# Will this change to a Trainium2 kernel pass its check?

The kernel runs 3 model parts in a row (fnetb, mingru, cerebras) on the 8 cores of one Trainium2 chip. It is written with Tile and Bass and kept as a source tree under src/, which a build step joins into one file. The check builds it, runs it in the instruction-level simulator with the race detector on, and compares the outputs with a reference. The source before the change passes.

## The change

~~~diff
--- a/src/common/columns.py
+++ b/src/common/columns.py
@@ -1,33 +1,39 @@
 from concourse import mybir
+from src.common import ring
 from src.common.arena import BF, F32
 from src.common.tick import wait
 A = mybir.AluOpType
-PLAN = {"cols": ("const", 1024, (128, 112), F32), "vecs": ("const", 1472, (112, 128), BF)}
+PLAN = {"cols": ("const", 1024, (128, 112), F32), "vecs0": ("const", 1472, (24, 128), BF), "vecs1": ("const", 1728, (84, 128), BF)}
 class Columns:
     def __init__(self, core):
-        self.core, self.rows, self.first, self.n = core, [], {}, 0
-    def list(self, names):
+        self.core, self.first, self.n = core, {}, 0
+        self.groups = []
+    def list(self, tick, names):
+        rows, start = [], self.n
         for name in names:
             source = self.core.ins[name]
             self.first[name] = self.n
-            self.rows.append((self.n, source))
+            rows.append((self.n - start, source))
             self.n += source.shape[0] // 128
-    def loads(self):
-        return [lambda at=at, source=source: self.load(at, source) for at, source in self.rows]
-    def load(self, at, source):
-        c, vecs = self.core, self.core.mem["vecs"]
+        self.groups.append((tick, start, rows))
+    def loads(self, group):
+        tick, _, rows = self.groups[group]
+        return [lambda at=at, source=source: self.load(tick, self.core.mem[f"vecs{group}"], at, source) for at, source in rows]
+    def load(self, tick, vecs, at, source):
         n = source.shape[0] // 128
-        c.small.by(c.SP.dma_start(out=vecs[at : at + n, :], in_=source.rearrange("(r p) -> r p", p=128)), 16)
-        c.holds(c.small, vecs)
-    def build(self):
-        c, mem, n = self.core, self.core.mem, self.n
-        wait(c.PE, *c.small.now)
-        v = c.pe.by(c.PE.matmul(c.bank[7][:, 0:n], lhsT=mem["vecs"][0:n, :], rhs=mem["ident"][0:n, 0:n], start=True, stop=True))
+        tick.by(self.core.SP.dma_start(out=vecs[at : at + n, :], in_=source.rearrange("(r p) -> r p", p=128)), 16)
+        self.core.holds(tick, vecs)
+    def build(self, group):
+        c, mem, (tick, start, rows) = self.core, self.core.mem, self.groups[group]
+        vecs, n = mem[f"vecs{group}"], rows[-1][0] + rows[-1][1].shape[0] // 128
+        bank = ring.take(c, 7)
+        wait(c.PE, *tick.now)
+        v = c.pe.by(c.PE.matmul(bank[:, 0:n], lhsT=vecs[0:n, :], rhs=mem["ident"][0:n, 0:n], start=True, stop=True))
         wait(c.DVE, c.pe, v)
-        c.dve.by(c.DVE.tensor_copy(mem["cols"][:, 0:n], c.bank[7][:, 0:n]))
-        c.evacuated[7] = [c.dve.now]
-        c.holds(c.pe, mem["vecs"], mem["ident"], c.bank[7])
-        c.holds(c.dve, mem["cols"], c.bank[7])
+        c.dve.by(c.DVE.tensor_copy(mem["cols"][:, start : start + n], bank[:, 0:n]))
+        ring.done(c, 7, c.dve)
+        c.holds(c.pe, vecs, mem["ident"], bank)
+        c.holds(c.dve, mem["cols"])
     def col(self, name, i):
         j = self.first[name] + i
         return self.core.mem["cols"][:, j : j + 1]
--- a/src/common/consts.py
+++ b/src/common/consts.py
@@ -18,7 +18,7 @@
     c.holds(c.dve, *c.names("ident32", "ident", "ones"))
 def row(core, name):
     return core.ins[name].rearrange("(o d) -> o d", o=1)
-def put(core, name, vector):
-    core.late.by(core.SP.dma_start(out=core.mem[name][:], in_=row(core, vector)), 16)
-    core.holds(core.late, core.mem[name])
+def put(core, tick, name, vector):
+    tick.by(core.SP.dma_start(out=core.mem[name][:], in_=row(core, vector)), 16)
+    core.holds(tick, core.mem[name])
 
--- a/src/common/core.py
+++ b/src/common/core.py
@@ -9,16 +9,16 @@
         nc = tc.nc
         self.PE, self.ACT, self.DVE, self.POOL, self.SP = nc.tensor, nc.scalar, nc.vector, nc.gpsimd, nc.sync
         self.pe, self.act, self.dve, self.pool = (Tick(tc, n) for n in ("pe", "act", "dve", "pool"))
-        self.first, self.small, self.late = (Tick(tc, n) for n in ("first", "small", "late"))
+        self.first, self.early, self.small, self.late = (Tick(tc, n) for n in ("first", "early", "small", "late"))
         self.table = [Tick(tc, f"table{i}") for i in range(7)]
         self.mem = Arena(nc)
         self.bank = self.mem.banks
         self.columns = Columns(self)
         self.stream = Stream(self)
         self.links = Links(self)
-        self.listed = [self.pe, self.act, self.dve, self.pool, self.first, self.small, self.late]
+        self.listed = [self.pe, self.act, self.dve, self.pool, self.first, self.early, self.small, self.late]
         self.listed += self.table + self.stream.ticks
-        self.together = [self.first, self.small, self.late, *self.table]
+        self.together = [self.first, self.early, self.small, self.late, *self.table]
         self.free = {}
         self.marks = {}
         self.evacuated = [[] for _ in range(8)]
--- a/src/common/stream.py
+++ b/src/common/stream.py
@@ -77,7 +77,8 @@
         loads, last = [self.by_name[name] for name in names], {}
         for load in loads:
             assert load.tensor is not None, f"{load.name} has not been issued: its place is still taken"
-            last.update({tick.name: (tick, n) for tick, n in load.landed})
+            for tick, n in load.landed:
+                last[tick.name] = max(last.get(tick.name, (tick, 0)), (tick, n), key=lambda pair: pair[1])
         waits(self.core.PE, last.values())
         return [load.tensor for load in loads] if len(names) > 1 else loads[0].tensor
     def free(self, *names):
--- a/src/fnetb/down.py
+++ b/src/fnetb/down.py
@@ -2,6 +2,7 @@
 def product(core, s, xt, ready):
     c, mem = core, core.mem
     w = c.stream.use(*(f"fdown{k}" for k in range(6)))
+    wait(c.PE, *c.spread)
     at, counts = slice(128 * s, 128 * s + 128), []
     mm = lambda o, lhsT, rhs, **flags: c.PE.matmul(o, lhsT=lhsT, rhs=rhs, skip_group_check=True, **flags)
     for h in (0, 1):
@@ -12,7 +13,7 @@
         if s == 0:
             for i in range(3):
                 mm(out[:, 128 * i : 128 * i + 128], xt[:, 0, 3 * h + i, :], mem["ident"][:], start=False, stop=False)
-            wait(c.PE, *c.late.now)
+            wait(c.PE, *c.early.now)
             ins = mm(out, mem["ones"][:], mem["down_bias"][:, columns], start=False, stop=True)
         counts.append(c.pe.by(ins))
     c.holds(c.pe, mem["hidden"], c.bank[2 * s], c.bank[2 * s + 1])
--- a/src/fnetb/finish.py
+++ b/src/fnetb/finish.py
@@ -8,7 +8,6 @@
     c, st, V, counts = core, core.mem["stat"], core.DVE, []
     wide, keep, gain, bias = c.names("wide", "keep", "gain_rows", "bias_rows")
     wait(V, c.dve, counted)
-    wait(V, *c.spread)
     for h, bank in enumerate(norm.halves(c)):
         at = slice(384 * h, 384 * h + 384)
         v = c.dve.by(V.scalar_tensor_tensor(wide[:, at], bank, st[:, 0:1], gain[:, at], op0=A.subtract, op1=A.mult))
--- a/src/fnetb/tables.py
+++ b/src/fnetb/tables.py
@@ -1,5 +1,4 @@
 from concourse import bass
-from src.common import ring
 from src.common.tick import wait
 def load(core):
     c, mem, ins = core, core.mem, core.ins
@@ -24,15 +23,15 @@
     c.holds(c.table[6], x_rows)
 def spread_rows(core):
     c, mem = core, core.mem
-    wait(c.PE, *c.late.now)
+    wait(c.PE, *c.early.now)
     for i, name in enumerate(("gain", "bias")):
         for h in (0, 1):
-            bank, at = ring.take(c, 4 + 2 * i + h), slice(384 * h, 384 * h + 384)
+            bank, at = c.bank[2 * i + h], slice(384 * h, 384 * h + 384)
             v = c.pe.by(c.PE.matmul(bank[:, 0:384], lhsT=mem["ones"][:], rhs=mem[f"{name}_row"][:, at], start=True, stop=True))
-            wait(c.ACT, c.pe, v)
-            c.act.by(c.ACT.copy(mem[f"{name}_rows"][:, at], bank[:, 0:384]))
-            ring.done(c, 4 + 2 * i + h, c.act)
-    c.holds(c.pe, *c.names("ones", "gain_row", "bias_row"), *c.bank[4:8])
-    c.holds(c.act, *c.names("gain_rows", "bias_rows"))
-    c.spread = c.act.now
+            wait(c.DVE, c.pe, v)
+            c.dve.by(c.DVE.tensor_copy(mem[f"{name}_rows"][:, at], bank[:, 0:384]))
+            c.holds(c.dve, bank)
+    c.holds(c.pe, *c.names("ones", "gain_row", "bias_row"), *c.bank[0:4])
+    c.holds(c.dve, *c.names("gain_rows", "bias_rows"))
+    c.spread = c.dve.now
 
--- a/src/fnetb/up.py
+++ b/src/fnetb/up.py
@@ -4,10 +4,12 @@
 from src.common.tick import wait, waits
 from src.fnetb.config import UP_BIAS
 GELU = mybir.ActivationFunctionType.Gelu_apprx_tanh
-def up(core, xt, ready):
+def up(core, xt, ready, between):
     c, hidden, done = core, core.mem["hidden"], ([], [])
     w = c.stream.use(*(f"fup{k}" for k in range(6)))
     for slot in (0, 1):
+        if slot:
+            between()
         waits(c.PE, ready[slot])
         for n in range(3):
             i = 4 + (3 * slot + n) % 4
--- a/src/plan.py
+++ b/src/plan.py
@@ -9,19 +9,21 @@
 def place(core):
     for table in (consts.PLAN, columns.PLAN, shared.PLAN, fnetb.TENSORS, mingru.TENSORS, cerebras.TENSORS):
         core.mem.plan(table)
-    core.columns.list(fnetb_config.COLUMNS + mingru_config.COLUMNS + cerebras_config.COLUMNS)
+    core.columns.list(core.early, fnetb_config.COLUMNS)
+    core.columns.list(core.small, mingru_config.COLUMNS + cerebras_config.COLUMNS)
 def stream(core):
     ins, values = core.ins, core.mem["values"]
     keys = lambda first, last: cerebras.keys(ins, first, last)
     early = lambda a, b: cerebras.values(ins, values, a, b, "values, first half")
     later = lambda a, b: cerebras.values(ins, values, a, b, "values, second half")
-    vectors = (("gain_row", "fnetb_g_b0"), ("bias_row", "fnetb_b_b0"), ("down_bias", "fnetb_b_m0down"), ("out_bias", "mingru_b_o"))
-    vectors += (("v_bias", "cerebras_b_v"), ("o_bias", "cerebras_b_o"), ("end_bias", "cerebras_b_down"))
-    small = core.columns.loads() + [lambda v=v: consts.put(core, *v) for v in vectors]
+    first = (("gain_row", "fnetb_g_b0"), ("bias_row", "fnetb_b_b0"), ("down_bias", "fnetb_b_m0down"))
+    last = (("out_bias", "mingru_b_o"), ("v_bias", "cerebras_b_v"), ("o_bias", "cerebras_b_o"), ("end_bias", "cerebras_b_down"))
+    early_rows = core.columns.loads(0) + [lambda v=v: consts.put(core, core.early, *v) for v in first]
+    small = core.columns.loads(1) + [lambda v=v: consts.put(core, core.late, *v) for v in last]
     tables, up, down, gates, sides = fnetb.tables(ins), fnetb.up(ins), fnetb.down(ins), mingru.gates(ins), mingru.sides(ins)
     gated, gated_down, heads, dense = mingru.up(ins), mingru.down(ins), cerebras.heads(ins), cerebras.dense(ins)
-    rows = [*tables, lambda: load_rows(core), *small[:3], *up[:1], *small[3:7], *up[1:2], *small[7:11], *up[2:3], *small[11:16], *up[3:4], *small[16:], *up[4:]]
-    rows += [*down, *keys(0, 4), *gates, *sides, *early(0, 3), *keys(4, 10), *early(3, 8), *keys(10, 13), *gated, *gated_down]
+    rows = [*early_rows, *tables, lambda: load_rows(core), *up, *down[:4], *small[:5], *down[4:5], *small[5:10], *down[5:], *small[10:], *keys(0, 4)]
+    rows += [*gates, *sides, *early(0, 3), *keys(4, 10), *early(3, 8), *keys(10, 13), *gated, *gated_down]
     rows += [*keys(13, 16), *heads[:4], *later(8, 16), *heads[4:6], ("rows",), *heads[6:], *dense]
     core.stream.list(rows)
 
--- a/src/schedule.py
+++ b/src/schedule.py
@@ -47,17 +47,17 @@
     ready = tokens.evacuate(c)
     sums.send(c, 0, columns.product(c, 1, ready))
     columns.product(c, 0, ready)
-    c.columns.build()
-    gates.biases(c)
+    c.columns.build(0)
     preload(c, F.Gelu_apprx_tanh)
     summed = sums.receive(c, 0)
-    tables.spread_rows(c)
     c.stream.pump()
     xt = c.mem["xt0"]
     ready = turn_over(c, 0, summed, fnetb.EPS, True, xt, fnetb.GAIN, fnetb.BIAS, idle=16)
-    hid = up.up(c, xt, ready)
+    hid = up.up(c, xt, ready, lambda: tables.spread_rows(c))
     c.stream.pump()
     sums.send(c, 1, down.product(c, 1, xt, hid[1]))
+    c.columns.build(1)
+    gates.biases(c)
     down.product(c, 0, xt, hid[0])
 def turn_over(c, e, ready, eps, centred, xt, gain, bias=None, keep=None, flips="", idle=0):
     pieces = norm.halves(c)
~~~

## Review

The diff moves columns.build, gates.biases and spread_rows inside src/schedule.py and changes spread_rows to banks 0 to 3 with DVE copies. This look at src/schedule.py asks which steps stand before and after up.up, where spread_rows now stands between the two slots.

~~~text
$ cat -n src/schedule.py | sed -n '1,80p'
1	from concourse import mybir
2	from src import plan
3	from src.cerebras import dense, finish as last, heads, intake, mix, out as output, prepare, scores, weights, widen
4	from src.cerebras.keys import BANKS, Keys
5	from src.common import consts, norm, sums
6	from src.common.arena import BF
7	from src.common.core import Core
8	from src.common.flip import flip
9	from src.common.ready import preload, spare, warm
10	from src.common.tick import wait, waits
11	from src.fnetb import angles, columns, config as fnetb, down, finish, tables, tokens, up
12	from src.mingru import carry, config as mingru, gates, out, scan, sides, trail, up as gated
13	F = mybir.ActivationFunctionType
14	def run(tc, ins, outs):
15	    c = Core(tc, ins, outs)
16	    plan.place(c)
17	    plan.stream(c)
18	    c.turned, c.keys, c.pairs, c.scanned = [], Keys(c), 0, [0, 0]
19	    gathers = [c.nc.dram_tensor(f"gather{i}", list(out.shape), BF) for i, out in enumerate(outs)]
20	    with c.section("all layers"):
21	        fnet_layer(c)
22	        gates_part(c, gathers[0])
23	        gated_part(c)
24	        attention(c, hand_over(c), gathers)
25	        dense_part(c, gathers)
26	    for target, gathered in zip(outs, gathers):
27	        store(c, target[:, :], gathered[:, :])
28	def store(c, out, source):
29	    for arm in c.tc.SwitchCoreId([mybir.EngineType.SP], n=128):
30	        if arm.logical % 8 == 0:
31	            c.SP.dma_start(out=out, in_=source, max_dma_last_dim=1536)
32	def fnet_layer(c):
33	    consts.load(c)
34	    tables.load(c)
35	    c.stream.pump()
36	    consts.build(c)
37	    c.rank = c.DVE.partition_id()
38	    warm(c, 36)
39	    c.links.greet(c.table[1].now)
40	    spare(c)
41	    angles.turn(c, 0)
42	    angles.turn(c, 1)
43	    for k in range(8):
44	        if k + 2 < 8:
45	            angles.turn(c, k + 2)
46	        tokens.add(c, k)
47	    ready = tokens.evacuate(c)
48	    sums.send(c, 0, columns.product(c, 1, ready))
49	    columns.product(c, 0, ready)
50	    c.columns.build()
51	    gates.biases(c)
52	    preload(c, F.Gelu_apprx_tanh)
53	    summed = sums.receive(c, 0)
54	    tables.spread_rows(c)
55	    c.stream.pump()
56	    xt = c.mem["xt0"]
57	    ready = turn_over(c, 0, summed, fnetb.EPS, True, xt, fnetb.GAIN, fnetb.BIAS, idle=16)
58	    hid = up.up(c, xt, ready)
59	    c.stream.pump()
60	    sums.send(c, 1, down.product(c, 1, xt, hid[1]))
61	    down.product(c, 0, xt, hid[0])
62	def turn_over(c, e, ready, eps, centred, xt, gain, bias=None, keep=None, flips="", idle=0):
63	    pieces = norm.halves(c)
64	    v = norm.stats(c, pieces, eps, centred, ready, keep)
65	    c.keys.flip(flips)
66	    warm(c, idle)
67	    flipped = flip(c, xt, norm.scale(c, pieces, centred, v), gain, bias)
68	    warm(c, 12)
69	    return sums.share(c, e, xt, flipped)
70	def gates_part(c, gather):
71	    mem = c.mem
72	    summed = sums.receive(c, 1)
73	    c.stream.pump()
74	    c.keys.flip("aaaa")
75	    v = norm.stats(c, norm.halves(c), fnetb.EPS, True, summed)
76	    kept = finish.rows(c, v)
77	    c.keys.flip("aaaa")
78	    v = finish.mean_square(c, kept, mingru.EPS)
79	    pieces = [mem["keep"][:, 384 * h : 384 * h + 384] for h in (0, 1)]
80	    wait(c.ACT, c.dve, kept[1])
~~~

src/schedule.py lines 57-69 showed turn_over (norm.halves, norm.scale, flip, sums.share) ahead of up.up, and down.product after it; the waits stand in other files. The change now writes banks 0 to 3 between the slots of up.up, so this grep asks which code in src/ uses the banks, ring.take, evacuated and halves.

~~~text
$ grep -rnE 'bank\[|banks|ring\.|evacuated|def halves|def take|def done|\.spread' src
src/schedule.py:54:    tables.spread_rows(c)
src/common/sums.py:8:            ins = c.PE.matmul(c.bank[2 * s + h][:, 0:384], lhsT=lhsT, rhs=rhs(h), start=i == 0, stop=i == len(terms) - 1)
src/common/sums.py:10:    c.holds(c.pe, c.bank[2 * s], c.bank[2 * s + 1])
src/common/sums.py:15:    a = c.act.by(c.ACT.copy(out[:, 0:384], c.bank[2 * s][:, 0:384]))
src/common/sums.py:17:    d = c.dve.by(c.DVE.tensor_copy(out[:, 384:768], c.bank[2 * s + 1][:, 0:384]))
src/common/sums.py:18:    c.holds(c.act, out, c.bank[2 * s])
src/common/sums.py:19:    c.holds(c.dve, out, c.bank[2 * s + 1])
src/common/sums.py:34:        ins = c.PE.matmul(c.bank[h][:, 0:384], lhsT=c.mem["ident"][:], rhs=came[:, 384 * h : 384 * h + 384], start=False, stop=True, skip_group_check=True)
src/common/sums.py:36:    c.holds(c.pe, came, c.mem["ident"], c.bank[0], c.bank[1])
src/common/flip.py:19:            ins = c.PE.matmul(c.bank[h][:, 128 * i : 128 * i + 128], lhsT=rows[:, at : at + 128], rhs=ident[:], start=True, stop=True)
src/common/flip.py:27:            ins = gained(c, h, xt[:, 0, j, :], c.bank[h][:, 128 * i : 128 * i + 128], c.columns.col(gain, j), c.columns.col(bias, j) if bias else None)
src/common/flip.py:29:        c.holds(tick, xt, c.bank[h], c.mem["cols"])
src/common/norm.py:6:def halves(core):
src/common/norm.py:7:    return [core.bank[h][:, 0:384] for h in (0, 1)]
src/common/arena.py:9:        self.banks = [nc.alloc_psum_tensor(f"bank{i}", [128, 512], F32) for i in range(8)]
src/common/core.py:15:        self.bank = self.mem.banks
src/common/core.py:24:        self.evacuated = [[] for _ in range(8)]
src/common/columns.py:25:        v = c.pe.by(c.PE.matmul(c.bank[7][:, 0:n], lhsT=mem["vecs"][0:n, :], rhs=mem["ident"][0:n, 0:n], start=True, stop=True))
src/common/columns.py:27:        c.dve.by(c.DVE.tensor_copy(mem["cols"][:, 0:n], c.bank[7][:, 0:n]))
src/common/columns.py:28:        c.evacuated[7] = [c.dve.now]
src/common/columns.py:29:        c.holds(c.pe, mem["vecs"], mem["ident"], c.bank[7])
src/common/columns.py:30:        c.holds(c.dve, mem["cols"], c.bank[7])
src/common/ring.py:2:def take(core, i):
src/common/ring.py:3:    waits(core.PE, core.evacuated[i])
src/common/ring.py:4:    return core.bank[i]
src/common/ring.py:5:def done(core, i, tick):
src/common/ring.py:6:    core.evacuated[i] = [tick.now]
src/common/ring.py:7:    core.holds(tick, core.bank[i])
src/common/ready.py:3:    ident, out = core.mem["ident"][:], ring.take(core, i)[:, 0:128]
src/fnetb/down.py:8:        out, columns = c.bank[2 * s + h][:, 0:384], slice(384 * h, 384 * h + 384)
src/fnetb/down.py:18:    c.holds(c.pe, mem["hidden"], c.bank[2 * s], c.bank[2 * s + 1])
src/fnetb/tokens.py:10:        ins = c.PE.matmul(c.bank[4 + j][:], lhsT=lhsT, rhs=mem["angles"][:, k, :], start=k == 0, stop=k == 7)
src/fnetb/tokens.py:16:        bank = c.bank[4 + j]
src/fnetb/tokens.py:19:            c.DVE.tensor_copy(out[:, j, 0:256], bank[:, 0:256])
src/fnetb/tokens.py:20:            c.dve.by(c.DVE.tensor_scalar(out[:, j, 256:512], bank[:, 256:512], -1.0, None, op0=mybir.AluOpType.mult))
src/fnetb/tokens.py:23:            c.ACT.copy(out[:, j, 0:256], bank[:, 0:256])
src/fnetb/tokens.py:24:            c.act.by(c.ACT.activation(out[:, j, 256:512], bank[:, 256:512], COPY, scale=-1.0))
src/fnetb/tokens.py:26:        c.evacuated[4 + j] = [tick.now]
src/fnetb/tokens.py:28:    c.holds(c.pe, *c.names("x_cols", "angles"), *c.bank[0:7])
src/fnetb/angles.py:3:    c, mem, bank = core, core.mem, core.bank[k % 4]
(137 lines in all)
~~~

The grep stopped at 40 of 137 lines, so its list is incomplete; src/common/flip.py lines 19 and 27 and src/common/sums.py lines 8-36 use banks 0 to 3. Hazards: bank 0 or 1 overwritten by spread_rows before flip has read it, bank 2 or 3 against the sends, the columns, early and late counts, and the vecs bytes. This read asks which engines read bank 0 and 1 in flip.

~~~text
$ cat -n src/common/flip.py | sed -n '1,40p'
1	from concourse import mybir
2	from src.common.tick import wait
3	A = mybir.AluOpType
4	IDENTITY = mybir.ActivationFunctionType.Identity
5	def gained(core, act, out, piece, gain, bias):
6	    if act:
7	        return core.ACT.activation(out, piece, IDENTITY, bias=bias if bias is not None else 0.0, scale=gain)
8	    if bias is None:
9	        return core.DVE.tensor_scalar(out, piece, gain, None, op0=A.mult)
10	    return core.DVE.tensor_scalar(out, piece, gain, bias, op0=A.mult, op1=A.add)
11	def flip(core, xt, counts, gain, bias=None):
12	    c, rows, ident = core, core.mem["rows"], core.mem["ident"]
13	    wait(c.PE, c.dve, counts[0])
14	    wait(c.PE, c.act, counts[1])
15	    flipped = []
16	    for h in (0, 1):
17	        for i in range(3):
18	            at = 128 * (3 * h + i)
19	            ins = c.PE.matmul(c.bank[h][:, 128 * i : 128 * i + 128], lhsT=rows[:, at : at + 128], rhs=ident[:], start=True, stop=True)
20	        flipped.append(c.pe.by(ins))
21	    c.holds(c.pe, rows, ident)
22	    for h, eng, tick in ((0, c.DVE, c.dve), (1, c.ACT, c.act)):
23	        wait(eng, c.pe, flipped[h])
24	        wait(eng, *c.links.lent.now)
25	        for i in range(3):
26	            j = 3 * h + i
27	            ins = gained(c, h, xt[:, 0, j, :], c.bank[h][:, 128 * i : 128 * i + 128], c.columns.col(gain, j), c.columns.col(bias, j) if bias else None)
28	        tick.by(ins)
29	        c.holds(tick, xt, c.bank[h], c.mem["cols"])
30	    return [c.dve.now, c.act.now]
~~~

The same grep pointed to src/common/sums.py lines 8-36, where banks 0 to 3 are written and evacuated. This read asks what receive and share wait on, which ready list slot 0 and slot 1 of up.up carry, and who last reads banks 2 and 3 before spread_rows writes them.

~~~text
$ cat -n src/common/sums.py | sed -n '1,60p'
1	from src.common.tick import wait
2	def product(core, s, terms):
3	    c, counts = core, []
4	    for h in (0, 1):
5	        for i, (lhsT, rhs, ready) in enumerate(terms):
6	            if ready:
7	                wait(c.PE, *ready)
8	            ins = c.PE.matmul(c.bank[2 * s + h][:, 0:384], lhsT=lhsT, rhs=rhs(h), start=i == 0, stop=i == len(terms) - 1)
9	        counts.append(c.pe.by(ins))
10	    c.holds(c.pe, c.bank[2 * s], c.bank[2 * s + 1])
11	    return counts
12	def copy(core, s, out, counts):
13	    c = core
14	    wait(c.ACT, c.pe, counts[0])
15	    a = c.act.by(c.ACT.copy(out[:, 0:384], c.bank[2 * s][:, 0:384]))
16	    wait(c.DVE, c.pe, counts[1])
17	    d = c.dve.by(c.DVE.tensor_copy(out[:, 384:768], c.bank[2 * s + 1][:, 0:384]))
18	    c.holds(c.act, out, c.bank[2 * s])
19	    c.holds(c.dve, out, c.bank[2 * s + 1])
20	    return a, d
21	def send(core, e, counts):
22	    c, out, into = core, core.mem["send"], core.mem[f"recv{e}"]
23	    for eng in (c.ACT, c.DVE):
24	        wait(eng, *c.links.sent.now)
25	    a, d = copy(c, 1, out, counts)
26	    wait(c.POOL, c.act, a)
27	    wait(c.POOL, c.dve, d)
28	    c.links.to_pair(c.links.pair[e], c.links.sent, into[:], out[:])
29	    c.holds(c.pool, into, out)
30	def receive(core, e):
31	    c, counts, came = core, [], core.mem[f"recv{e}"]
32	    wait(c.PE, *c.links.pair[e].now)
33	    for h in (0, 1):
34	        ins = c.PE.matmul(c.bank[h][:, 0:384], lhsT=c.mem["ident"][:], rhs=came[:, 384 * h : 384 * h + 384], start=False, stop=True, skip_group_check=True)
35	        counts.append((c.pe, c.pe.by(ins)))
36	    c.holds(c.pe, came, c.mem["ident"], c.bank[0], c.bank[1])
37	    return counts
38	def share(core, e, xt, ready):
39	    c = core
40	    for tick, n in ready:
41	        wait(c.POOL, tick, n)
42	    c.links.to_pair(c.links.shared[e], c.links.lent, xt[:, 1], xt[:, 0])
43	    c.holds(c.pool, xt)
44	    return [ready, [c.links.shared[e].now]]
~~~

sums.py lines 44 and 39-41 show that slot 0 of share carries both flipped counts, DVE and ACT, which flip.py line 30 takes after the reads of banks 0 and 1. The diff also moves the small loads after pieces of down in the row list. This read of src/common/stream.py asks when a row is issued, where pump stops, and what it waits on.

~~~text
$ cat -n src/common/stream.py | sed -n '1,80p'
1	from src.common.arena import REGION
2	from src.common.tick import Tick, wait, waits
3	UNIT, UNITS, DEPTH = 1536, REGION["ring"][1] // 1536, 5
4	RUN = 512
5	PART = 2048
6	def cut(out, source):
7	    shape = out.shape
8	    n, d = (1, shape[1]) if len(shape) == 2 else shape[1:]
9	    run = RUN if 2 * d > 2 * RUN else None
10	    if len(shape) == 2:
11	        k = -(-2 * d // PART)
12	        return [(out[:, i * d // k : (i + 1) * d // k], source[:, i * d // k : (i + 1) * d // k], run) for i in range(k)]
13	    if run:
14	        return [(out[:, i, :], source[:, i, :], run) for i in range(n)]
15	    step = -(-n // -(-2 * n * d // PART))
16	    return [(out[:, i : min(i + step, n), :], source[:, i : min(i + step, n), :], None) for i in range(0, n, step)]
17	class Load:
18	    def __init__(self, name, source, shape, units, at):
19	        self.name, self.source, self.shape, self.units, self.at = name, source, shape, units, at
20	        self.tensor, self.landed, self.freed = None, [], None
21	class Stream:
22	    def __init__(self, core):
23	        self.core, self.ticks = core, [Tick(core.tc, f"load{i}") for i in range(DEPTH)]
24	        self.rows, self.loads, self.by_name, self.next, self.head, self.issued, self.flown = [], [], {}, 0, 0, 0, 0
25	        self.placed = []
26	    def list(self, rows):
27	        for row in rows:
28	            if callable(row) or len(row) != 4:
29	                self.rows.append(row)
30	                continue
31	            name, source, shape, units = row
32	            if self.head % UNITS + units > UNITS:
33	                self.head += UNITS - self.head % UNITS
34	            load = Load(name, source, shape, units, self.head)
35	            self.head += units
36	            self.rows.append(load)
37	            self.loads.append(load)
38	            self.by_name[name] = load
39	    def pump(self):
40	        while self.next < len(self.rows) and self.write(self.rows[self.next]):
41	            self.next += 1
42	    def write(self, row):
43	        c = self.core
44	        if isinstance(row, Load):
45	            return self.ring_load(row)
46	        if callable(row):
47	            row()
48	            return True
49	        if len(row) == 1:
50	            if row[0] in c.marks:
51	                wait(c.SP, *c.marks[row[0]])
52	            return row[0] in c.marks
53	        if row[4] not in c.free:
54	            return False
55	        self.placed += self.fly(row[3], row[1], row[2], c.free[row[4]])
56	        return True
57	    def fly(self, out, source, tensor, free):
58	        c, raised = self.core, []
59	        for to, piece, run in cut(out, source):
60	            tick = self.ticks[self.flown % DEPTH]
61	            self.flown += 1
62	            wait(c.SP, *tick.now)
63	            waits(c.SP, free)
64	            raised.append((tick, tick.by(c.SP.dma_start(out=to, in_=piece, max_dma_last_dim=run), 16)))
65	            c.holds(tick, tensor)
66	        return raised
67	    def ring_load(self, load):
68	        c, i = self.core, self.issued
69	        over = [x for x in self.loads[:i] if x.at < load.at + load.units - UNITS and x.at + x.units > load.at - UNITS]
70	        if any(x.freed is None for x in over):
71	            return False
72	        load.tensor = c.mem.place(load.name, "ring", load.at % UNITS * UNIT, load.shape)
73	        load.landed = self.fly(load.tensor[:], load.source, load.tensor, [(c.pe, max(x.freed for x in over))] if over else [])
74	        self.issued += 1
75	        return True
76	    def use(self, *names):
77	        loads, last = [self.by_name[name] for name in names], {}
78	        for load in loads:
79	            assert load.tensor is not None, f"{load.name} has not been issued: its place is still taken"
80	            last.update({tick.name: (tick, n) for tick, n in load.landed})
~~~

stream.py lines 39-56 and 67-75 show that pump runs callables at once and stops at a ring load whose older overlap is not freed. The diff splits vecs at 1472 into 1472 and 1728, loads gain_row, bias_row and down_bias first, and writes gain_rows later. This grep asks which tiles src/ places at which region and byte.

~~~text
$ grep -rnE '\("[a-z]+", [0-9]+, ?\(|REGION *=|_row|vecs|"const"' src
src/schedule.py:54:    tables.spread_rows(c)
src/common/arena.py:3:REGION = {"const": (0, 7168), "keys": (7168, 49152), "values": (56320, 49152), "ring": (105472, 67584), "act": (173056, 39744)}
src/common/shared.py:3:    "xt0": ("act", 0, (128, 2, 6, 128), BF), "xt1": ("act", 3072, (128, 2, 6, 128), BF), "hidden": ("act", 6144, (128, 12, 256), BF),
src/common/shared.py:4:    "send": ("act", 12288, (128, 768), BF), "rows": ("act", 13824, (128, 768), BF), "keep": ("act", 15360, (128, 768), BF),
src/common/shared.py:6:    "stat": ("act", 39424, (128, 8), F32), "raw": ("act", 39456, (128, 12), F32), "spare": ("act", 39520, (128, 8), F32),
src/common/shared.py:7:    "square_sums": ("act", 39552, (128, 2), F32),
src/common/consts.py:5:    "ident32": ("const", 0, (128, 128), F32), "ident": ("const", 512, (128, 128), BF), "ones": ("const", 1984, (1, 128), BF), "hello": ("const", 2240, (16, 16), BF),
src/common/columns.py:5:PLAN = {"cols": ("const", 1024, (128, 112), F32), "vecs": ("const", 1472, (112, 128), BF)}
src/common/columns.py:18:        c, vecs = self.core, self.core.mem["vecs"]
src/common/columns.py:20:        c.small.by(c.SP.dma_start(out=vecs[at : at + n, :], in_=source.rearrange("(r p) -> r p", p=128)), 16)
src/common/columns.py:21:        c.holds(c.small, vecs)
src/common/columns.py:25:        v = c.pe.by(c.PE.matmul(c.bank[7][:, 0:n], lhsT=mem["vecs"][0:n, :], rhs=mem["ident"][0:n, 0:n], start=True, stop=True))
src/common/columns.py:29:        c.holds(c.pe, mem["vecs"], mem["ident"], c.bank[7])
src/fnetb/tables.py:21:def load_rows(core):
src/fnetb/tables.py:22:    c, x_rows = core, core.mem["x_rows"]
src/fnetb/tables.py:23:    c.table[6].by(c.SP.dma_start(out=x_rows[:], in_=c.ins["fnetb_x"][bass.ds(c.rank_on_sp * 128, 128), :]), 16)
src/fnetb/tables.py:24:    c.holds(c.table[6], x_rows)
src/fnetb/tables.py:25:def spread_rows(core):
src/fnetb/tables.py:31:            v = c.pe.by(c.PE.matmul(bank[:, 0:384], lhsT=mem["ones"][:], rhs=mem[f"{name}_row"][:, at], start=True, stop=True))
src/fnetb/tables.py:33:            c.act.by(c.ACT.copy(mem[f"{name}_rows"][:, at], bank[:, 0:384]))
src/fnetb/tables.py:35:    c.holds(c.pe, *c.names("ones", "gain_row", "bias_row"), *c.bank[4:8])
src/fnetb/tables.py:36:    c.holds(c.act, *c.names("gain_rows", "bias_rows"))
src/fnetb/plan.py:4:    "cos_t": ("values", 0, (128, 2, 1024), BF), "sin_t": ("values", 4096, (128, 2, 1024), BF), "x_cols": ("values", 8192, (128, 8, 384), BF),
src/fnetb/plan.py:5:    "angles": ("values", 14336, (128, 8, 512), BF), "x_rows": ("values", LATER, (128, 768), BF), "mixed": ("values", LATER + 3072, (128, 3, 512), BF),
src/fnetb/plan.py:6:    "gain_rows": ("values", LATER + 6144, (128, 768), BF), "bias_rows": ("values", LATER + 7680, (128, 768), BF),
src/fnetb/plan.py:7:    "wide": ("values", LATER + 9216, (128, 768), F32), "gain_row": ("act", 23040, (1, 768), BF), "bias_row": ("act", 24576, (1, 768), BF),
src/fnetb/plan.py:8:    "down_bias": ("const", 2304, (1, 768), BF),
src/fnetb/columns.py:13:        terms.append((mem["ident"][:], lambda h: mem["x_rows"][:, 384 * h : 384 * h + 384], c.table[6].now))
src/fnetb/columns.py:18:        c.holds(c.pe, mem["x_rows"], mem["ident"])
src/fnetb/finish.py:9:    wide, keep, gain, bias = c.names("wide", "keep", "gain_rows", "bias_rows")
src/plan.py:6:from src.fnetb.tables import load_rows
src/plan.py:18:    vectors = (("gain_row", "fnetb_g_b0"), ("bias_row", "fnetb_b_b0"), ("down_bias", "fnetb_b_m0down"), ("out_bias", "mingru_b_o"))
src/plan.py:23:    rows = [*tables, lambda: load_rows(core), *small[:3], *up[:1], *small[3:7], *up[1:2], *small[7:11], *up[2:3], *small[11:16], *up[3:4], *small[16:], *up[4:]]
src/mingru/plan.py:9:    "carry": ("values", LATER + 23264, (128, 2, 6), F32), "step_t": ("act", 35680, (12, 128), F32), "steps_t": ("act", 31584, (12, 8, 128), F32), "opened": ("act", 3072, (128, 2, 256), BF),
src/mingru/plan.py:10:    "forget_bias": ("const", 5376, (128, 12), F32), "out_bias": ("const", 3840, (1, 768), BF),
src/cerebras/widen.py:7:    c, mem, x, rows = core, core.mem, core.mem["all_x"], core.mem["wide_rows"]
src/cerebras/widen.py:27:            ins = c.PE.matmul(c.bank[j][:, 128 * i : 128 * i + 128], lhsT=mem["wide_rows"][:, at : at + 128], rhs=mem["ident"][:], start=True, stop=True)
src/cerebras/widen.py:37:    c.holds(c.pe, *c.names("wide_rows", "ident"), *c.bank[0:4])
src/cerebras/plan.py:3:    "v_bias": ("const", 5440, (1, 384), BF), "o_bias": ("const", 6208, (1, 192), BF), "ones32": ("const", 6592, (128, 1), F32),
src/cerebras/plan.py:4:    "quarter": ("const", 6624, (128, 192), BF),
(50 lines in all)
~~~

src/common/consts.py line 5 puts ones at const 1984, so vecs1 at 1728 with 128 BF values of 2 bytes ends at 1984; src/fnetb/plan.py lines 6-8 put gain_row at act 23040, gain_rows at LATER + 6144, down_bias at const 2304. This grep asks which other tiles lie at those bytes, and what LATER is.

~~~text
$ grep -rnE '"(act|values|const|keys)", |LATER =|late\.now|small\.now|\.late|\.small' src
src/common/core.py:11:        self.pe, self.act, self.dve, self.pool = (Tick(tc, n) for n in ("pe", "act", "dve", "pool"))
src/common/core.py:12:        self.first, self.small, self.late = (Tick(tc, n) for n in ("first", "small", "late"))
src/common/core.py:19:        self.listed = [self.pe, self.act, self.dve, self.pool, self.first, self.small, self.late]
src/common/core.py:21:        self.together = [self.first, self.small, self.late, *self.table]
src/common/shared.py:3:    "xt0": ("act", 0, (128, 2, 6, 128), BF), "xt1": ("act", 3072, (128, 2, 6, 128), BF), "hidden": ("act", 6144, (128, 12, 256), BF),
src/common/shared.py:4:    "send": ("act", 12288, (128, 768), BF), "rows": ("act", 13824, (128, 768), BF), "keep": ("act", 15360, (128, 768), BF),
src/common/shared.py:5:    **{f"recv{e}": ("act", 16896 + 1536 * e, (128, 768), BF) for e in range(4)},
src/common/shared.py:6:    "stat": ("act", 39424, (128, 8), F32), "raw": ("act", 39456, (128, 12), F32), "spare": ("act", 39520, (128, 8), F32),
src/common/shared.py:7:    "square_sums": ("act", 39552, (128, 2), F32),
src/common/consts.py:5:    "ident32": ("const", 0, (128, 128), F32), "ident": ("const", 512, (128, 128), BF), "ones": ("const", 1984, (1, 128), BF), "hello": ("const", 2240, (16, 16), BF),
src/common/consts.py:22:    core.late.by(core.SP.dma_start(out=core.mem[name][:], in_=row(core, vector)), 16)
src/common/consts.py:23:    core.holds(core.late, core.mem[name])
src/common/columns.py:5:PLAN = {"cols": ("const", 1024, (128, 112), F32), "vecs": ("const", 1472, (112, 128), BF)}
src/common/columns.py:20:        c.small.by(c.SP.dma_start(out=vecs[at : at + n, :], in_=source.rearrange("(r p) -> r p", p=128)), 16)
src/common/columns.py:21:        c.holds(c.small, vecs)
src/common/columns.py:24:        wait(c.PE, *c.small.now)
src/fnetb/down.py:15:            wait(c.PE, *c.late.now)
src/fnetb/tables.py:27:    wait(c.PE, *c.late.now)
src/fnetb/plan.py:2:LATER = 24576
src/fnetb/plan.py:4:    "cos_t": ("values", 0, (128, 2, 1024), BF), "sin_t": ("values", 4096, (128, 2, 1024), BF), "x_cols": ("values", 8192, (128, 8, 384), BF),
src/fnetb/plan.py:5:    "angles": ("values", 14336, (128, 8, 512), BF), "x_rows": ("values", LATER, (128, 768), BF), "mixed": ("values", LATER + 3072, (128, 3, 512), BF),
src/fnetb/plan.py:6:    "gain_rows": ("values", LATER + 6144, (128, 768), BF), "bias_rows": ("values", LATER + 7680, (128, 768), BF),
src/fnetb/plan.py:7:    "wide": ("values", LATER + 9216, (128, 768), F32), "gain_row": ("act", 23040, (1, 768), BF), "bias_row": ("act", 24576, (1, 768), BF),
src/fnetb/plan.py:8:    "down_bias": ("const", 2304, (1, 768), BF),
src/mingru/plan.py:2:LATER = 24576
src/mingru/plan.py:4:    "state": ("values", LATER, (128, 6, 256), F32), "product": ("values", LATER + 6144, (128, 6, 256), F32),
src/mingru/plan.py:5:    "decay": ("values", LATER + 12288, (128, 4, 128), F32), "drop": ("values", LATER + 14336, (128, 4, 128), F32),
src/mingru/plan.py:6:    "feed": ("values", LATER + 16384, (128, 4, 128), F32), "side": ("values", LATER + 18432, (128, 6, 256), BF),
src/mingru/plan.py:7:    "last": ("values", LATER + 22528, (128, 2, 12), F32),
src/mingru/plan.py:8:    "step": ("values", LATER + 22624, (128, 12), F32), "carries": ("values", LATER + 23072, (128, 4, 12), F32),
src/mingru/plan.py:9:    "carry": ("values", LATER + 23264, (128, 2, 6), F32), "step_t": ("act", 35680, (12, 128), F32), "steps_t": ("act", 31584, (12, 8, 128), F32), "opened": ("act", 3072, (128, 2, 256), BF),
src/mingru/plan.py:10:    "forget_bias": ("const", 5376, (128, 12), F32), "out_bias": ("const", 3840, (1, 768), BF),
src/mingru/out.py:11:            terms.append((mem["ones"][:], lambda h: mem[bias][:, 384 * h : 384 * h + 384], c.late.now))
src/cerebras/mix.py:20:    c.holds(c.pe, *c.names("new_v", "spread", "values", "weights_t"), out)
src/cerebras/plan.py:3:    "v_bias": ("const", 5440, (1, 384), BF), "o_bias": ("const", 6208, (1, 192), BF), "ones32": ("const", 6592, (128, 1), F32),
src/cerebras/plan.py:4:    "quarter": ("const", 6624, (128, 192), BF),
src/cerebras/plan.py:5:    "flipped_keys": ("keys", 0, (128, 192, 128), BF), "values": ("values", 0, (128, 48, 512), BF),
src/cerebras/plan.py:6:    "row_in": ("act", 16896, (64, 768), BF), "rows_in": ("act", 23040, (64, 768), BF), "stat_in": ("act", 39584, (64, 8), F32),
src/cerebras/plan.py:7:    "raw_in": ("act", 39616, (64, 12), F32), "all_mix": ("act", 26112, (128, 8, 192), BF),
src/cerebras/plan.py:8:    "all_x": ("act", 18432, (128, 8, 102), F32), "x_sent": ("act", 29600, (128, 102), F32), "h_t": ("act", 3072, (128, 12, 64), BF), "q_t": ("act", 4608, (128, 192), BF),
(49 lines in all)
~~~

src/common/shared.py line 5 ends recv at 16896 + 4 * 1536 = 23040, where gain_row begins; LATER + 6144 is shared with product of src/mingru/plan.py line 4, and rows_in shares 23040. This read of src/fnetb/down.py, as it stood before the change, asks which flags start banks 0 to 3 and what PE waits on before them.

~~~text
$ cat -n src/fnetb/down.py | sed -n '1,30p'
1	from src.common.tick import wait
2	def product(core, s, xt, ready):
3	    c, mem = core, core.mem
4	    w = c.stream.use(*(f"fdown{k}" for k in range(6)))
5	    at, counts = slice(128 * s, 128 * s + 128), []
6	    mm = lambda o, lhsT, rhs, **flags: c.PE.matmul(o, lhsT=lhsT, rhs=rhs, skip_group_check=True, **flags)
7	    for h in (0, 1):
8	        out, columns = c.bank[2 * s + h][:, 0:384], slice(384 * h, 384 * h + 384)
9	        for f in range(12):
10	            wait(c.PE, *ready[f // 4])
11	            ins = mm(out, mem["hidden"][:, f, at], w[f // 2][:, f % 2, columns], start=f == 0, stop=s == 1 and f == 11)
12	        if s == 0:
13	            for i in range(3):
14	                mm(out[:, 128 * i : 128 * i + 128], xt[:, 0, 3 * h + i, :], mem["ident"][:], start=False, stop=False)
15	            wait(c.PE, *c.late.now)
16	            ins = mm(out, mem["ones"][:], mem["down_bias"][:, columns], start=False, stop=True)
17	        counts.append(c.pe.by(ins))
18	    c.holds(c.pe, mem["hidden"], c.bank[2 * s], c.bank[2 * s + 1])
19	    if s == 0:
20	        c.stream.free(*(f"fdown{k}" for k in range(6)))
21	        c.holds(c.pe, xt, *c.names("ident", "ones", "down_bias"))
22	    return counts
~~~

down.py lines 9-16 start each of banks 0 to 3 with start=f == 0, behind the added wait on c.spread, so the spread rows are overwritten only after their copy. The diff also drops wait(V, *c.spread) in src/fnetb/finish.py. This read asks which engines read gain_rows and bias_rows there and which count orders them.

~~~text
$ cat -n src/fnetb/finish.py | sed -n '1,40p'
1	from concourse import mybir
2	from src.common import norm
3	from src.common.rsqrt import rsqrt
4	from src.common.tick import wait
5	A = mybir.AluOpType
6	SQUARE = mybir.ActivationFunctionType.Square
7	def rows(core, counted):
8	    c, st, V, counts = core, core.mem["stat"], core.DVE, []
9	    wide, keep, gain, bias = c.names("wide", "keep", "gain_rows", "bias_rows")
10	    wait(V, c.dve, counted)
11	    wait(V, *c.spread)
12	    for h, bank in enumerate(norm.halves(c)):
13	        at = slice(384 * h, 384 * h + 384)
14	        v = c.dve.by(V.scalar_tensor_tensor(wide[:, at], bank, st[:, 0:1], gain[:, at], op0=A.subtract, op1=A.mult))
15	    for h in (0, 1):
16	        at = slice(384 * h, 384 * h + 384)
17	        wait(V, c.dve, v - 1 + h)
18	        counts.append(c.dve.by(V.scalar_tensor_tensor(keep[:, at], wide[:, at], st[:, 2:3], bias[:, at], op0=A.mult, op1=A.add)))
19	    c.holds(c.dve, st, wide, keep, gain, bias, c.bank[0], c.bank[1])
20	    return counts
21	def mean_square(core, ready, eps):
22	    c, mem, st = core, core.mem, core.mem["stat"]
23	    total = mem["square_sums"]
24	    for h in (0, 1):
25	        at = slice(384 * h, 384 * h + 384)
26	        wait(c.ACT, c.dve, ready[h])
27	        ins = c.ACT.activation(mem["rows"][:, at], mem["keep"][:, at], SQUARE, scale=768**-0.5, accum_out=total[:, h : h + 1])
28	    a = c.act.by(ins)
29	    wait(c.DVE, c.act, a)
30	    v = c.dve.by(c.DVE.tensor_tensor(st[:, 1:2], total[:, 0:1], total[:, 1:2], op=A.add))
31	    wait(c.DVE, c.dve, v)
32	    c.holds(c.act, *c.names("rows", "square_sums", "keep"))
33	    v = rsqrt(c, st[:, 1:2], eps, st)
34	    c.holds(c.dve, st, total)
35	    return v
~~~

finish.py lines 10-18 show DVE alone reading gain_rows and bias_rows, behind wait(V, c.dve, counted); with the copies on DVE too, the count taken later likely covers them. The split of columns remains. This grep asks which columns each group lists, who reads columns and forget_bias, and who takes ring banks.

~~~text
$ grep -rnE 'COLUMNS|columns\.col|columns\.(build|first)|ring\.(take|done)|biases|forget_bias|(GAIN|BIAS)[A-Z_]* *[,=]|UNITS|"f(up|down)' src
src/schedule.py:50:    c.columns.build()
src/schedule.py:51:    gates.biases(c)
src/schedule.py:57:    ready = turn_over(c, 0, summed, fnetb.EPS, True, xt, fnetb.GAIN, fnetb.BIAS, idle=16)
src/schedule.py:112:    ready = turn_over(c, 2, summed, mingru.EPS, False, mem["xt0"], mingru.MLP_GAIN, keep=mem["keep"], flips="aaaa", idle=12)
src/common/flip.py:27:            ins = gained(c, h, xt[:, 0, j, :], c.bank[h][:, 128 * i : 128 * i + 128], c.columns.col(gain, j), c.columns.col(bias, j) if bias else None)
src/common/stream.py:3:UNIT, UNITS, DEPTH = 1536, REGION["ring"][1] // 1536, 5
src/common/stream.py:32:            if self.head % UNITS + units > UNITS:
src/common/stream.py:33:                self.head += UNITS - self.head % UNITS
src/common/stream.py:69:        over = [x for x in self.loads[:i] if x.at < load.at + load.units - UNITS and x.at + x.units > load.at - UNITS]
src/common/stream.py:72:        load.tensor = c.mem.place(load.name, "ring", load.at % UNITS * UNIT, load.shape)
src/common/ready.py:3:    ident, out = core.mem["ident"][:], ring.take(core, i)[:, 0:128]
src/fnetb/down.py:4:    w = c.stream.use(*(f"fdown{k}" for k in range(6)))
src/fnetb/down.py:20:        c.stream.free(*(f"fdown{k}" for k in range(6)))
src/fnetb/config.py:2:COLUMNS = ("fnetb_g_a0", "fnetb_b_a0", "fnetb_b_m0up")
src/fnetb/config.py:3:GAIN, BIAS, UP_BIAS = COLUMNS
src/fnetb/tables.py:30:            bank, at = ring.take(c, 4 + 2 * i + h), slice(384 * h, 384 * h + 384)
src/fnetb/tables.py:34:            ring.done(c, 4 + 2 * i + h, c.act)
src/fnetb/plan.py:14:    return [(f"fup{k}", w[128 * k : 128 * k + 128, :], (128, 1536), 2) for k in range(6)]
src/fnetb/plan.py:17:    return [(f"fdown{k}", w[k], (128, 2, 768), 2) for k in range(6)]
src/fnetb/up.py:9:    w = c.stream.use(*(f"fup{k}" for k in range(6)))
src/fnetb/up.py:14:            bank = ring.take(c, i)
src/fnetb/up.py:21:                ins = c.ACT.activation(hidden[:, f, tokens(slot)], bank[:, 128 * j : 128 * j + 128], GELU, bias=c.columns.col(UP_BIAS, f), scale=1.0)
src/fnetb/up.py:23:            ring.done(c, i, c.act)
src/fnetb/up.py:25:    c.stream.free(*(f"fup{k}" for k in range(6)))
src/plan.py:12:    core.columns.list(fnetb_config.COLUMNS + mingru_config.COLUMNS + cerebras_config.COLUMNS)
src/mingru/gates.py:6:from src.mingru.config import F_BIAS, OPEN, U_BIAS
src/mingru/gates.py:8:def biases(core):
src/mingru/gates.py:9:    c, out, cols = core, core.mem["forget_bias"], core.columns.span(F_BIAS, 0, 6)
src/mingru/gates.py:21:        bank = ring.take(c, 5 + n)
src/mingru/gates.py:29:            fed = c.dve.by(c.DVE.scalar_tensor_tensor(feed, u, c.columns.col(U_BIAS, f), drop, op0=A.add, op1=A.mult))
src/mingru/gates.py:31:                ring.done(c, 5 + n, c.dve)
src/mingru/gates.py:37:    c.holds(c.act, *c.names("decay", "drop", "forget_bias"), *c.bank[5:8])
src/mingru/gates.py:40:    c, mem, bias = core, core.mem, core.mem["forget_bias"]
src/mingru/config.py:3:COLUMNS = ("mingru_g_a", "mingru_b_u", "mingru_b_f", "mingru_g_m")
src/mingru/config.py:4:GAIN, U_BIAS, F_BIAS, MLP_GAIN = COLUMNS
src/mingru/sides.py:8:    bank = ring.take(core, i)
src/mingru/sides.py:23:        ring.done(c, 4 + i, c.act)
src/mingru/plan.py:10:    "forget_bias": ("const", 5376, (128, 12), F32), "out_bias": ("const", 3840, (1, 768), BF),
src/mingru/up.py:14:            bank, r = ring.take(c, 4 + p), p % 2
src/mingru/up.py:24:            ring.done(c, 4 + p, c.dve)
(60 lines in all)
~~~

config.py line 2 lists three fnetb columns; fup and fdown take 2 units each (src/fnetb/plan.py lines 14 and 17), 24 units together, and UNITS is 67584 // 1536 = 44. With the 6 units of cos_d and sin_d ahead of them, 30 of 44, the small loads behind them need no freed place. gates.biases now follows build(1); this read asks what engine and wait it uses.

~~~text
$ cat -n src/mingru/gates.py | sed -n '1,45p'
1	from concourse import mybir
2	from src.common import ring
3	from src.common.project import project
4	from src.common.tick import wait, waits
5	from src.mingru import scan
6	from src.mingru.config import F_BIAS, OPEN, U_BIAS
7	A, SIGMOID = mybir.AluOpType, mybir.ActivationFunctionType.Sigmoid
8	def biases(core):
9	    c, out, cols = core, core.mem["forget_bias"], core.columns.span(F_BIAS, 0, 6)
10	    wait(c.DVE, *c.dve.now)
11	    c.DVE.tensor_scalar(out[:, 0:6], cols, OPEN, None, op0=A.add)
12	    c.dve.by(c.DVE.tensor_scalar(out[:, 6:12], cols, OPEN, -1.0, op0=A.add, op1=A.mult))
13	    c.holds(c.dve, out, c.mem["cols"])
14	def weight(core, name, f):
15	    return lambda k: core.stream.by_name[f"{name}{k // 2}"].tensor[:, k % 2, 128 * f : 128 * f + 128]
16	def forget_and_feed(core, xt, slot, ready):
17	    c, mem = core, core.mem
18	    c.stream.use(*(f"g{n}{k}" for n in "fu" for k in range(3)))
19	    waits(c.PE, ready)
20	    for n in range(3):
21	        bank = ring.take(c, 5 + n)
22	        for j in range(4):
23	            ins = project(c, bank[:, 128 * j : 128 * j + 128], weight(c, "gu" if j % 2 else "gf", 2 * n + j // 2), xt, slot)
24	        wait(c.ACT, c.pe, c.pe.by(ins))
25	        wait(c.DVE, c.act, opened(c, bank, n))
26	        for j in (0, 1):
27	            decay, drop, feed = (mem[t][:, 2 * (c.pairs % 2) + j, :] for t in ("decay", "drop", "feed"))
28	            f, u = 2 * n + j, bank[:, 256 * j + 128 : 256 * j + 256]
29	            fed = c.dve.by(c.DVE.scalar_tensor_tensor(feed, u, c.columns.col(U_BIAS, f), drop, op0=A.add, op1=A.mult))
30	            if j:
31	                ring.done(c, 5 + n, c.dve)
32	            c.scanned[c.pairs % 2] = scan.local(c, slot, f, decay, feed, fed)
33	        c.pairs += 1
34	    if slot:
35	        c.stream.free(*(f"g{n}{k}" for n in "fu" for k in range(3)))
36	    c.holds(c.pe, xt, *c.bank[5:8])
37	    c.holds(c.act, *c.names("decay", "drop", "forget_bias"), *c.bank[5:8])
38	    c.holds(c.dve, *c.names("decay", "drop", "feed", "cols"), *c.bank[5:8])
39	def opened(core, bank, n):
40	    c, mem, bias = core, core.mem, core.mem["forget_bias"]
41	    wait(c.ACT, c.dve, c.scanned[c.pairs % 2])
42	    for j in (0, 1):
43	        f, at, piece = 2 * n + j, 2 * (c.pairs % 2) + j, bank[:, 256 * j : 256 * j + 128]
44	        c.ACT.activation(mem["decay"][:, at, :], piece, SIGMOID, bias=bias[:, f : f + 1], scale=1.0)
45	        a = c.act.by(c.ACT.activation(mem["drop"][:, at, :], piece, SIGMOID, bias=bias[:, 6 + f : 7 + f], scale=-1.0))
~~~

gates.py lines 8-13 run on DVE behind wait(c.DVE, *c.dve.now), so they follow the copy of build(1); ACT reads forget_bias at line 44. What is left is the point where spread_rows stands. This read of src/fnetb/up.py asks what PE, ACT and DVE wait on around it, and whether DVE has work there.

~~~text
$ cat -n src/fnetb/up.py | sed -n '1,30p'
1	from concourse import mybir
2	from src.common import ring
3	from src.common.project import project, tokens
4	from src.common.tick import wait, waits
5	from src.fnetb.config import UP_BIAS
6	GELU = mybir.ActivationFunctionType.Gelu_apprx_tanh
7	def up(core, xt, ready):
8	    c, hidden, done = core, core.mem["hidden"], ([], [])
9	    w = c.stream.use(*(f"fup{k}" for k in range(6)))
10	    for slot in (0, 1):
11	        waits(c.PE, ready[slot])
12	        for n in range(3):
13	            i = 4 + (3 * slot + n) % 4
14	            bank = ring.take(c, i)
15	            for j in range(4):
16	                at = 128 * (4 * n + j)
17	                ins = project(c, bank[:, 128 * j : 128 * j + 128], lambda k: w[k][:, at : at + 128], xt, slot)
18	            wait(c.ACT, c.pe, c.pe.by(ins))
19	            for j in range(4):
20	                f = 4 * n + j
21	                ins = c.ACT.activation(hidden[:, f, tokens(slot)], bank[:, 128 * j : 128 * j + 128], GELU, bias=c.columns.col(UP_BIAS, f), scale=1.0)
22	            c.act.by(ins)
23	            ring.done(c, i, c.act)
24	            done[slot].append(c.act.now)
25	    c.stream.free(*(f"fup{k}" for k in range(6)))
26	    c.holds(c.pe, xt, *c.bank[4:8])
27	    c.holds(c.act, hidden, c.mem["cols"])
28	    return done
~~~

The diff puts the hook after slot 0 of up.up has waited on ready[0], the DVE and ACT counts of flip; no step there waits on a later one. Still open by reading: the row count of group 1, src/common/tick.py, and what norm.stats returns.

## Verdict

1. The change splits the columns into two groups, loads the fnetb vectors first on a tick early, and moves spread_rows between the slots of up.up, on banks 0 to 3 with DVE copies.
2. Banks 0 and 1: flip.py 22-30 reads them on DVE and ACT; sums.py 44 gives both counts to slot 0, and up.py 11 makes PE wait before the hook.
3. Banks 2 and 3: sums.py 15-17 copies them on ACT and DVE before those counts, so the same waits cover them. down.product waits on c.spread before start=f == 0 overwrites them.
4. gain_rows: DVE writes and reads them; finish.py 10 waits on counted, likely a later DVE count, which replaces the dropped wait.
5. Bytes: vecs0 is 1472 to 1728, vecs1 ends at 1984 where ones begins; gain_row at 23040 follows recv, whose four tiles end there.
6. Counts: cos_d, sin_d, up and down need 30 of 44 units, so pump issues early, small and late rows without a freed place; each wait then takes the full count.
7. build(1) takes bank 7 through the ring; biases follows on DVE behind its own wait; finish.py 26 makes ACT wait on a later DVE count.
8. The risk that weighs most is the overwrite of banks 0 to 3, and it is closed. Open: the rows of group 1, assumed to fit 84, and tick.py, unread.

Forecast: passes.

## The check

~~~text
tile_stack_fnetb_mingru_cerebras.py: 50 modules, 1629 lines
Relative error of output 0 in the simulator: 3.646e-03
Relative error of output 1 in the simulator: 6.246e-03
Relative error of output 2 in the simulator: 7.350e-03
1 passed
~~~

## What the pass rests on

The check printed 1 passed. The wait on c.spread in down.product is the one line read that orders the DVE copies of banks 0 to 3 before down overwrites them; ready[f // 4] there holds ACT counts of up.py line 24. This grep in lib/concourse asks where RaceCondition and the race detector are declared.

~~~text
$ grep -rnE 'RaceCondition|race_detect|happens.before|vector.clock' lib/concourse
(library or docs, not printed)
~~~

The result listed lib/concourse/race_detector.pyi lines 41-54, where RaceCondition and five subclasses of it are declared, and did not show how two accesses are compared. The patch takes away the added wait on c.spread in src/fnetb/down.py alone. The question is whether another order still covers the DVE copies, or the detector names a bank.

spread_rows now puts the gain and bias rows into banks 0 to 3 and copies them to gain_rows and bias_rows on DVE. The wait of PE on c.spread in down.product orders those DVE reads before down's first matmul starts the banks anew. The other waits of down.product that were read are on ACT counts from up.up and on DMA counts (the fdown loads and early), and the ACT lines of up.up wait on PE alone. Without the wait, PE's write to bank 2 should be unordered with DVE's read of it for bias_rows, a data race.

~~~diff
--- a/src/fnetb/down.py
+++ b/src/fnetb/down.py
@@ -2,7 +2,6 @@
 def product(core, s, xt, ready):
     c, mem = core, core.mem
     w = c.stream.use(*(f"fdown{k}" for k in range(6)))
-    wait(c.PE, *c.spread)
     at, counts = slice(128 * s, 128 * s + 128), []
     mm = lambda o, lhsT, rhs, **flags: c.PE.matmul(o, lhsT=lhsT, rhs=rhs, skip_group_check=True, **flags)
     for h in (0, 1):
~~~

Data race: the race detector should stop the run with RaceCondition on bank2, between the PE matmul of down.product for slot 1 and the DVE copy of spread_rows.

~~~text
tile_stack_fnetb_mingru_cerebras.py: 50 modules, 1628 lines
E   concourse.bass_interp.WorkerRaceCondition: Worker process crashed during simulation: 5 (exit code 1), 6 (exit code 1), 7 (exit code 1), 8 (exit code 1)
E   Worker 5 raised bass_rust.PsumBankConflict: PSUM bank conflict (core 4): PE WRITE(bank2) and the earlier DVE READ(bank2) both use PSUM bank 2, partitions 0-31, and nothing orders them: the earlier instruction is DVE instruction #31 and engine PE is only synchronized with DVE instructions through #28. Two engines may not access one 2048-byte PSUM bank within the same 32-partition quadrant at the same time, reads included and whether or not their bytes overlap (here partitions 0-127 on DVE and 0-127 on PE): the bank is one single-ported RAM per partition and the hardware does not arbitrate. On trn2 the NEFF runs to completion and NRT reports TRAINIUM_NC_ERROR_TYPE_PSUM_COLLISION (NRT_EXEC_COMPLETED_WITH_ERR, code 1004), a colliding read can return corrupted data and a colliding Activation or DVE write is mostly dropped; measured for every pairing of a PE write, an Activation read or write and a DVE read or write in one block, clean across quadrants and across banks. Order the two with a semaphore wait, or put them on different banks. (neuron-cc's scheduler fences such pairs, in a p
E   Prior Instruction I-1735 : DVE TensorCopy wait:S[pe]>=26 out=[dt.bfloat16@timed_kernel/bias_rows_122_set:[[768, 128], [1, 384]]] in=[dt.float32@bank2_set:[[512, 128], [1, 384]]]  update:S[dve]++1 layer=timed_kernel
E   Current Instruction I-1878 :  PE Matmult wait:S[act]>=14 out=[dt.float32@bank2_set:[[512, 128], [1, 384]]] in=[dt.bfloat16@timed_kernel/fdown0_242_set:[[1536, 128], [1, 384]], dt.bfloat16@timed_kernel/hidden_103_set+128:[[3072, 128], [1, 128]]] start_tensor_calc=True stop_tensor_calc=False tile_size=(128, 128) tile_position=(0, 0)  layer=timed_kernel
E   Prior READ AP: PhysicalAccessPattern(ap=[[512, 128], [1, 384]], offset=0, dtype=dt.float32, dynamic_ap_info=None, memref='bank2', memsetref='bank2_set', shape_register=None, bass_ap=None)
E   Current WRITE AP: PhysicalAccessPattern(ap=[[512, 128], [1, 384]], offset=0, dtype=dt.float32, dynamic_ap_info=None, memref='bank2', memsetref='bank2_set', shape_register=None, bass_ap=None)
E   Prior Instruction Traceback:
E     File "test_sim_stack_fnetb_mingru_cerebras.py", line 1161, in test_tile_stack_fnetb_mingru_cerebras
E       _rtest()
E     File "test_sim_stack_fnetb_mingru_cerebras.py", line 867, in test_tile_stack_fnetb_mingru_cerebras
E       _ret = tile_stack_fnetb_mingru_cerebras_kernel(tc, ins, outs)
E     File "src/main.py:17, in tile_stack_fnetb_mingru_cerebras_kernel
E       schedule__run(tc, ins, outs)
E     File "src/schedule.py:21, in schedule__run
E       schedule__fnet_layer(c)
E     File "src/schedule.py:56, in schedule__fnet_layer
E       hid = fnetb_up__up(c, xt, ready, lambda: fnetb_tables__spread_rows(c))
E     File "src/fnetb/up.py:12, in fnetb_up__up
E       between()
E     File "src/schedule.py:56, in <lambda>
E       hid = fnetb_up__up(c, xt, ready, lambda: fnetb_tables__spread_rows(c))
E     File "src/fnetb/tables.py:32, in fnetb_tables__spread_rows
E       c.dve.by(c.DVE.tensor_copy(mem[f"{name}_rows"][:, at], bank[:, 0:384]))
E   Current Instruction Traceback:
E     File "test_sim_stack_fnetb_mingru_cerebras.py", line 1161, in test_tile_stack_fnetb_mingru_cerebras
E       _rtest()
E     File "test_sim_stack_fnetb_mingru_cerebras.py", line 867, in test_tile_stack_fnetb_mingru_cerebras
E       _ret = tile_stack_fnetb_mingru_cerebras_kernel(tc, ins, outs)
E     File "src/main.py:17, in tile_stack_fnetb_mingru_cerebras_kernel
E       schedule__run(tc, ins, outs)
E     File "src/schedule.py:21, in schedule__run
E       schedule__fnet_layer(c)
E     File "src/schedule.py:58, in schedule__fnet_layer
E       common_sums__send(c, 1, fnetb_down__product(c, 1, xt, hid[1]))
E     File "src/fnetb/down.py:11, in fnetb_down__product
E       ins = mm(out, mem["hidden"][:, f, at], w[f // 2][:, f % 2, columns], start=f == 0, stop=s == 1 and f == 11)
E     File "src/fnetb/down.py:6, in <lambda>
E       mm = lambda o, lhsT, rhs, **flags: c.PE.matmul(o, lhsT=lhsT, rhs=rhs, skip_group_check=True, **flags)
E   (The other workers' errors are in this exception's `raised`, and on stderr.)
1 failed
~~~

## Why

In the changed kernel, spread_rows in src/fnetb/tables.py puts the gain and bias rows into banks 0 to 3, and DVE copies them to gain_rows and bias_rows. down.product in src/fnetb/down.py then restarts these banks on PE, behind wait(c.PE, *c.spread), a DVE count. This kernel passed. With that wait alone removed, worker 5 raised PsumBankConflict: nothing ordered PE's write to bank2 after DVE instruction #31, the read for bias_rows, since PE was synchronized with DVE only through #28. The runs do not isolate the waits before spread_rows, the byte layout or the early, small and late counts.

To carry away: where PE reused the banks of spread_rows behind a wait on the copying engine's count (ring.take before the change, c.spread after it), the kernel passed; without the c.spread wait it failed.

Read before the verdict: src/schedule.py:1-80, src/common/flip.py:1-40, src/common/sums.py:1-60, src/common/stream.py:1-80, src/fnetb/down.py:1-30, src/fnetb/finish.py:1-40, src/mingru/gates.py:1-45, src/fnetb/up.py:1-30.
